# Will this change to a Trainium2 kernel pass its check?

The kernel runs 3 model parts in a row (fnetl, yuan, dsdec) on the 8 cores of one Trainium2 chip. It is written with Tile and Bass and kept as a source tree under src/, which a build step joins into one file. The check builds it, runs it in the instruction-level simulator with the race detector on, and compares the outputs with a reference. The source before the change passes.

## The change

~~~diff
--- a/src/common/kit.py
+++ b/src/common/kit.py
@@ -10,7 +10,7 @@
         self.evacs = 0
     def warm(self, us, bank=7):
         ps = self.ps.take(bank)
-        for _ in range(int(us / 0.22)):
+        for _ in range(int(us / 0.3)):
             self.nc.tensor.matmul(ps[:, :], self.ident[:], self.sb["zeros"][:], start=True, stop=True)
     def evac(self, out, in_, scale=None):
         self.evacs += 1
--- a/src/common/thin_mlp.py
+++ b/src/common/thin_mlp.py
@@ -4,7 +4,7 @@
     return [(b, min(P, half - b)) for b in range(0, half, P)]
 def gate_up(k, shared, w, half, bank):
     ps = k.ps.take(bank)
-    thin.project(k, ps, shared, lambda kt: [w[:, kt, g // 2, (g % 2) * half : (g % 2 + 1) * half] for g in range(GROUPS)])
+    thin.project(k, ps, shared, lambda kt: [w(kt)[:, g // 2, (g % 2) * half : (g % 2 + 1) * half] for g in range(GROUPS)])
     return ps
 def hidden(k, ps, half, rstd, s, hid):
     low, high = slice(0, 64), slice(64, P)
--- a/src/dsdec/config.py
+++ b/src/dsdec/config.py
@@ -10,6 +10,7 @@
 EPS = 1e-6
 SCALE = 0.072168784
 HALF = 342
+EARLY = 4
 PAD = 32
 SHARDS = {
     "dsdec_w_q": (None, SPLIT),
--- a/src/dsdec/finish.py
+++ b/src/dsdec/finish.py
@@ -1,6 +1,6 @@
 from src.common import thin, thin_mlp
 from src.common.types import ALU, GROUPS, P
-from src.dsdec.config import ALL_HEADS, CC, EPS, FIRST, HALF, HEADS, SEQS
+from src.dsdec.config import ALL_HEADS, CC, EARLY, EPS, FIRST, HALF, HEADS, SEQS
 from src.yuan.config import BULK
 def mixed(k, banks):
     nc, drow, cT, mixT = k.nc, k.sb["d.drow"], k.sb["d.cT"], k.sb["d.mixT"]
@@ -27,10 +27,13 @@
     x2, x = k.sb["d.x2"], k.sb["y.y1T"][:, :, BULK:]
     k.nc.vector.tensor_tensor(x2[:], thin.own_sum(k, banks[0]), x, op=ALU.add)
     thin.share(k, x2[:], k.cols["dsdec_g_m own"], ("d.xg", "d.sqt", "d.row"), banks[1])
+def weights(k):
+    first, rest = k.sb["d.wgu0"], k.sb["d.wgu1"]
+    return lambda kt: first[:, kt] if kt < EARLY else rest[:, kt - EARLY]
 def gate_up(k, banks):
     sb = k.sb
     rstd = thin.rstd(k, sb["d.small"], banks[1], EPS)
-    ps = thin_mlp.gate_up(k, sb["land.rows"], sb["d.wgu"], HALF, banks[0])
+    ps = thin_mlp.gate_up(k, sb["land.rows"], weights(k), HALF, banks[0])
     thin_mlp.hidden(k, ps, HALF, rstd, sb["d.s"], sb["d.hid"])
 def down(k, banks):
     sb = k.sb
--- a/src/dsdec/plan.py
+++ b/src/dsdec/plan.py
@@ -2,7 +2,7 @@
 from src.common.steps import STEP
 from src.common.stream import Load, down_parts, gate_up_parts, pieces, tiles
 from src.common.types import BF16, CORES, F32, P
-from src.dsdec.config import CC, HALF, HEADS, KV, LAT, PAD, ROT, ROW, S, SEQS, SI
+from src.dsdec.config import CC, EARLY, HALF, HEADS, KV, LAT, PAD, ROT, ROW, S, SEQS, SI
 BLOCKS = 3
 ROWS = SEQS * PAD
 def bufs():
@@ -25,7 +25,8 @@
         b("uv", (P, CC, HEADS * P), BF16, "sum", "mix"),
         b("turner", (P, P), BF16, "norm1", "query"),
         b("wo", (P, HEADS, 2048), BF16, "query", "mix"),
-        b("wgu", (P, 16, 2, 2 * HALF), BF16, "mix", "end"),
+        b("wgu0", (P, EARLY, 2, 2 * HALF), BF16, "query", "end"),
+        b("wgu1", (P, 16 - EARLY, 2, 2 * HALF), BF16, "mix", "end"),
         b("wd", (P, 2, BLOCKS, 2048), BF16, "mix", "end"),
         b("gc", (SEQS, LAT), BF16, "start", "attend"),
         b("cs", (SEQS, 2, 32), BF16, "start", "attend"),
@@ -81,8 +82,12 @@
     load("wkv", whole("w_kv"), "sum")
     load("uv", heads("w_uv"), "sum")
     cache(2, "query")
-    load("wo", whole("w_o"), "query")
-    load("wgu", lambda t, ins: gate_up_parts(t, ins["dsdec_w_gate"], ins["dsdec_w_up"]), "mix")
+    for half, step in enumerate(("query", "mix")):
+        rows = slice(half * EARLY * P, (EARLY, 16)[half] * P)
+        gate_up = lambda t, ins, rows=rows: gate_up_parts(t, ins["dsdec_w_gate"][rows, :], ins["dsdec_w_up"][rows, :])
+        load(f"wgu{half}", gate_up, step)
+        if half == 0:
+            load("wo", whole("w_o"), step)
     load("wd", lambda t, ins: down_parts(t, ins["dsdec_w_down"], HALF), "mix")
     return out
 
--- a/src/fnetl/mlp.py
+++ b/src/fnetl/mlp.py
@@ -17,8 +17,8 @@
             nc.scalar.activation(out, in_, ACT.Gelu_apprx_tanh, bias=bias)
         yield 1.1
 def down(k, par, banks, send=True):
-    nc, hT, w = k.nc, k.sb["f.hT." + par], k.sb["f.wdn"]
-    part = k.sb["f.part." + par]
+    nc, hT, w, part = k.nc, k.sb["f.hT." + par], k.sb["f.wdn"], k.sb["f.part." + par]
+    held = []
     for j, (first, n) in enumerate(TILES):
         rows = 8 * n
         for h in range(2):
@@ -26,10 +26,18 @@
             for m in range(HK):
                 lhsT = hT[:, m, 8 * first : 8 * first + rows]
                 nc.tensor.matmul(ps[:rows, :], lhsT, w[:, m, h * 512 : (h + 1) * 512], start=m == 0, stop=m == HK - 1)
-            k.evac(part[:rows, j, h * 512 : (h + 1) * 512], ps[:rows, :])
-        if send:
-            scatter(k, par, j)
+            held.append((part[:rows, j, h * 512 : (h + 1) * 512], ps[:rows, :]))
         yield 1.8
+        if j or send:
+            yield from copied(k, par, held, j if send else None)
+    yield from copied(k, par, held, None)
+def copied(k, par, held, tile):
+    if held:
+        while held:
+            k.evac(*held.pop(0))
+        if tile is not None:
+            scatter(k, par, tile)
+        yield 0.01
 def scatter(k, par, j):
     rows = 8 * TILES[j][1]
     part, recv = k.sb["f.part." + par], k.sb["f.recv." + par]
--- a/src/schedule.py
+++ b/src/schedule.py
@@ -1,4 +1,3 @@
-import itertools
 from concourse import bass
 from src.common import exchange, order, setup, vectors
 from src.common.kit import Kit
@@ -33,56 +32,55 @@
     dft.own_rows(k)
     vectors.load_own(k)
     dft.positions(k)
+    vectors.columns(k)
+    vectors.run(k)
 def fnet(k):
     norm1.run(k, dft.features(k))
     k.stream.pump(STEP["norm1"])
-    vectors.columns(k)
     norm1.fold(k, 2)
-    vectors.run(k)
     norm1.residual(k)
     prepare.masks(k)
     prepare.swap(k)
     cache.pads(k)
     cache.rotation(k)
     k.warm(3)
-    fold = prepare.fold(k)
-    order.together(mlp.up(k, "odd", (0, 1, 2, 3)), itertools.islice(fold, 4))
-    order.together(mlp.down(k, "odd", (0, 1, 2, 3)), itertools.islice(fold, 3))
-    order.run(fold)
-    k.stream.pump(STEP["norm2"])
+    order.run(mlp.up(k, "odd", (0, 1, 2, 3)))
+    order.run(mlp.down(k, "odd", (0, 1, 2, 3)))
     order.run(mlp.up(k, "even", FILL))
     norm2.run(k, "odd", norm2.sums(k, "odd", (0, 1)))
     k.filler.add("down.even", mlp.down(k, "even", FILL, send=False))
     k.filler.fill(3.5)
     handover.send(k, (2, 3))
+    order.run(prepare.fold(k))
     k.filler.finish("down.even")
     prepare.tables(k, 0)
-    k.warm(4)
+    k.warm(3)
 def yuan(k):
     qkv.run(k)
     for j in range(3):
         mlp.scatter(k, "even", j)
-    k.stream.pump(STEP["att"])
+    k.stream.pump(STEP["qkv"])
     attend.last_scores(k, 0)
     scored = attend.bulk_scores(k, (4, 5))
     attend.last_mix(k, (1, 2))
     thin_path.project(k, 3)
+    k.stream.pump(STEP["att"])
     order.run(attend.bulk_softmax(k, scored))
     k.nc.scalar.preload_act_table(ACT.Silu)
     k.warm(3)
     k.stream.pump(STEP["o"])
     order.run(attend.bulk_mix(k, scored, (6, 7, 4, 5)))
-    k.filler.add("norm2.even", norm2.even(k, (6, 7)))
     k.filler.add("o.bulk", bulk_o.project(k, FILL))
+    k.filler.fill(1.5)
     thin_path.attended(k, (0, 1))
     k.filler.finish("o.bulk")
+    order.run(norm2.even(k, (6, 7)))
+    order.run(cache.turn_up_keys(k, FILL))
     thin_path.gate_up(k, (2, 3))
-    order.run(cache.turn_up_keys(k, FILL))
     k.stream.pump(STEP["mlp"])
     order.run(cache.turn_cache(k, 0, FILL))
     thin_path.down(k, (0, 1))
-    k.filler.add("sum.bulk", bulk_o.attended(k, (4, 5, 6)))
-    k.filler.finish("sum.bulk")
+    order.run(bulk_o.attended(k, (4, 5, 6)))
     thin_path.finish(k, (2, 3))
 def dsdec(k):
     k.stream.pump(STEP["sum"])
@@ -90,32 +88,32 @@
     query.run(k, (0, 1, 2, 3))
     k.stream.pump(STEP["query"])
     order.run(bulk_mlp.token_norms(k, (4, 5)))
+    k.filler.add("gate_up", bulk_mlp.gate_up(k, FILL))
     order.run(cache.turn_cache(k, 2, FILL))
-    k.filler.add("gate_up", bulk_mlp.gate_up(k, FILL))
-    k.filler.fill(2)
     newtoken.run(k, 3)
     dsdec_attend.queries(k, 0)
+    k.filler.fill(2)
     scored = dsdec_attend.scores(k, 1)
     total = dsdec_attend.soften(k, *scored)
-    k.filler.fill(3)
+    k.filler.fill(2)
     dsdec_attend.flip(k, (0, 3))
     dsdec_attend.mix(k, total, 1)
     k.stream.pump(STEP["mix"])
-    k.filler.fill(3)
+    k.filler.fill(6)
     finish.mixed(k, (0, 2, 3))
     finish.project(k, 1)
-    norm2.store(k, "odd")
-    k.filler.fill(4)
+    k.filler.fill(6)
     finish.attended(k, (0, 2))
-    k.filler.fill(5)
+    k.filler.fill(6)
     finish.gate_up(k, (0, 1))
     k.filler.fill(2)
     finish.down(k, (2, 3))
-    norm2.output(k)
-    k.filler.fill(4)
-    finish.output(k, (0, 1))
     k.filler.finish("gate_up")
     k.filler.add("down", bulk_mlp.down(k, FILL))
+    k.filler.fill(2)
+    norm2.store(k, "odd")
+    finish.output(k, (0, 1))
+    norm2.output(k)
     k.filler.finish("down")
     order.run(bulk_mlp.output(k, (4, 5, 6, 7)))
 
--- a/src/yuan/plan.py
+++ b/src/yuan/plan.py
@@ -9,8 +9,8 @@
         return Buf("y." + name, shape, dtype, STEP[born], STEP[dies], landing, on)
     return [
         b("w3", (P, DK, 3, 256), BF16, "norm1", "qkv"),
-        b("whigh", (P, DK, 3, 256), BF16, "norm1", "down"),
-        b("tmp", (P, 2, 768), F32, "up", "down"),
+        b("whigh", (P, DK, 3, 256), BF16, "norm1", "over"),
+        b("tmp", (P, 2, 2, 768), F32, "down", "over"),
         b("cs", (P, 3, 2, P), BF16, "norm1", "over"),
         b("csT", (P, 2, T), F32, "over", "qkv"),
         b("swap", (P, P), BF16, "norm1", "qkv"),
@@ -30,7 +30,7 @@
         b("mixT", (P, HEADS, T), BF16, "att", "mlp"),
         b("wo", (P, HEADS, 2048), BF16, "norm1", "mlp"),
         b("wgu", (P, 2 * DK, 2, 2 * HALF), BF16, "norm1", "end"),
-        b("wd", (P, 2, BLOCKS, 2048), BF16, "norm2", "end"),
+        b("wd", (P, 2, BLOCKS, 2048), BF16, "qkv", "end"),
         b("small", (P, 2), F32, "mlp", "mlp"),
         b("part", (P, 512), BF16, "att", "sum"),
         b("x2", (P, 2, 32), F32, "o", "query"),
@@ -75,6 +75,6 @@
     load("cs", rotary)
     load("wo", lambda t, ins: pieces(t[:], tiles(ins["yuan_w_o"][:, :])))
     load("wgu", lambda t, ins: gate_up_parts(t, ins["yuan_w_gate"], ins["yuan_w_up"]))
-    load("wd", lambda t, ins: down_parts(t, ins["yuan_w_down"], HALF), "norm2")
+    load("wd", lambda t, ins: down_parts(t, ins["yuan_w_down"], HALF), "qkv")
     return out
 
--- a/src/yuan/prepare.py
+++ b/src/yuan/prepare.py
@@ -3,9 +3,10 @@
 def fold(k):
     nc, w3, high, tmp, gain = k.nc, k.sb["y.w3"], k.sb["y.whigh"], k.sb["y.tmp"], k.cols["yuan_g_a"]
     for d in range(DK):
-        low, part = flat(w3[:, d]), tmp[:, d % 2, :]
-        nc.scalar.mul(part, low, gain[:, d : d + 1])
-        nc.vector.scalar_tensor_tensor(low, flat(high[:, d]), gain[:, DK + d : DK + d + 1], part, op0=ALU.mult, op1=ALU.add)
+        low, up = tmp[:, d % 2, 0, :], tmp[:, d % 2, 1, :]
+        nc.scalar.mul(low, flat(w3[:, d]), gain[:, d : d + 1])
+        nc.scalar.mul(up, flat(high[:, d]), gain[:, DK + d : DK + d + 1])
+        nc.gpsimd.tensor_tensor(flat(w3[:, d]), low, up, op=ALU.add)
         yield 0
 def flat(ap):
     return ap.rearrange("p m n -> p (m n)")
--- a/src/yuan/thin_path.py
+++ b/src/yuan/thin_path.py
@@ -17,7 +17,7 @@
 def gate_up(k, banks):
     sb = k.sb
     rstd = thin.rstd(k, sb["y.small"], banks[1], EPS)
-    ps = thin_mlp.gate_up(k, sb["land.rows"], sb["y.wgu"], HALF, banks[0])
+    ps = thin_mlp.gate_up(k, sb["land.rows"], lambda kt: sb["y.wgu"][:, kt], HALF, banks[0])
     thin_mlp.hidden(k, ps, HALF, rstd, sb["y.s"], sb["y.hid"])
 def down(k, banks):
     sb = k.sb
~~~

## Review

The diff moves calls in src/schedule.py, among them prepare.fold, norm2.even and norm2.store. This look reads the first 80 lines of the old schedule: which calls stand between the STEP pumps, and what is the order before the change?

~~~text
$ cat -n src/schedule.py | sed -n '1,80p'
1	import itertools
2	from concourse import bass
3	from src.common import exchange, order, setup, vectors
4	from src.common.kit import Kit
5	from src.common.steps import STEP
6	from src.common.types import ACT
7	from src.dsdec import attend as dsdec_attend
8	from src.dsdec import cache, finish, newtoken, query
9	from src.dsdec import plan as dsdec_plan
10	from src.fnetl import dft, handover, mlp, norm1, norm2
11	from src.fnetl import plan as fnetl_plan
12	from src.yuan import attend, bulk_mlp, bulk_o, prepare, qkv, thin_path
13	from src.yuan import plan as yuan_plan
14	FILL = (4, 5, 6, 7)
15	def run(tc, ins, outs):
16	    bufs = setup.bufs() + vectors.bufs() + fnetl_plan.bufs() + yuan_plan.bufs() + dsdec_plan.bufs()
17	    loads = fnetl_plan.loads() + yuan_plan.loads() + dsdec_plan.loads()
18	    with tc.sbuf_pool(name="arena", bufs=1) as sbuf, tc.psum_pool(name="banks", bufs=1) as psum:
19	        k = Kit(tc, ins, outs, sbuf, psum, bufs, loads)
20	        k.bass, k.filler = bass, order.Filler()
21	        k.out_landings = {**norm2.landings(k.nc), **bulk_mlp.landings(k.nc)}
22	        landings = k.sb.landings() + [t[:, :, :] for t in k.out_landings.values()]
23	        dft.pads(k)
24	        k.stream.pump(STEP["start"])
25	        with exchange.opened(tc, landings) as k.ex, tc.manual_schedule():
26	            begin(k)
27	            fnet(k)
28	            yuan(k)
29	            dsdec(k)
30	def begin(k):
31	    setup.run(k)
32	    dft.tables(k)
33	    dft.own_rows(k)
34	    vectors.load_own(k)
35	    dft.positions(k)
36	def fnet(k):
37	    norm1.run(k, dft.features(k))
38	    k.stream.pump(STEP["norm1"])
39	    vectors.columns(k)
40	    norm1.fold(k, 2)
41	    vectors.run(k)
42	    norm1.residual(k)
43	    prepare.masks(k)
44	    prepare.swap(k)
45	    cache.pads(k)
46	    cache.rotation(k)
47	    k.warm(3)
48	    fold = prepare.fold(k)
49	    order.together(mlp.up(k, "odd", (0, 1, 2, 3)), itertools.islice(fold, 4))
50	    order.together(mlp.down(k, "odd", (0, 1, 2, 3)), itertools.islice(fold, 3))
51	    order.run(fold)
52	    k.stream.pump(STEP["norm2"])
53	    order.run(mlp.up(k, "even", FILL))
54	    norm2.run(k, "odd", norm2.sums(k, "odd", (0, 1)))
55	    k.filler.add("down.even", mlp.down(k, "even", FILL, send=False))
56	    k.filler.fill(3.5)
57	    handover.send(k, (2, 3))
58	    k.filler.finish("down.even")
59	    prepare.tables(k, 0)
60	    k.warm(4)
61	def yuan(k):
62	    qkv.run(k)
63	    for j in range(3):
64	        mlp.scatter(k, "even", j)
65	    k.stream.pump(STEP["att"])
66	    attend.last_scores(k, 0)
67	    scored = attend.bulk_scores(k, (4, 5))
68	    attend.last_mix(k, (1, 2))
69	    thin_path.project(k, 3)
70	    order.run(attend.bulk_softmax(k, scored))
71	    k.nc.scalar.preload_act_table(ACT.Silu)
72	    k.warm(3)
73	    k.stream.pump(STEP["o"])
74	    order.run(attend.bulk_mix(k, scored, (6, 7, 4, 5)))
75	    k.filler.add("norm2.even", norm2.even(k, (6, 7)))
76	    k.filler.add("o.bulk", bulk_o.project(k, FILL))
77	    thin_path.attended(k, (0, 1))
78	    k.filler.finish("o.bulk")
79	    thin_path.gate_up(k, (2, 3))
80	    order.run(cache.turn_up_keys(k, FILL))
~~~

The old order has prepare.fold before handover.send at lines 48-57 and norm2.even queued at line 75 ahead of o.bulk. The diff changes lifetimes of y.whigh, y.tmp and y.wd in src/yuan/plan.py. Which tiles share the landing or the steps there, and for how long does each live?

~~~text
$ cat -n src/yuan/plan.py | sed -n '1,80p'
1	from src.common.arena import Buf
2	from src.common.steps import STEP
3	from src.common.stream import Load, down_parts, gate_up_parts, pieces, tiles
4	from src.common.types import BF16, CORES, F32, P
5	from src.yuan.config import BULK, DK, HALF, HEADS, SLOT, T, TILES
6	BLOCKS = 3
7	def bufs():
8	    def b(name, shape, dtype, born, dies, landing=False, on=""):
9	        return Buf("y." + name, shape, dtype, STEP[born], STEP[dies], landing, on)
10	    return [
11	        b("w3", (P, DK, 3, 256), BF16, "norm1", "qkv"),
12	        b("whigh", (P, DK, 3, 256), BF16, "norm1", "down"),
13	        b("tmp", (P, 2, 768), F32, "up", "down"),
14	        b("cs", (P, 3, 2, P), BF16, "norm1", "over"),
15	        b("csT", (P, 2, T), F32, "over", "qkv"),
16	        b("swap", (P, P), BF16, "norm1", "qkv"),
17	        b("rope", (P, 3, T), F32, "qkv", "o"),
18	        b("plain", (P, 2, T), BF16, "qkv", "qkv"),
19	        b("turned", (P, 2, 2, T), F32, "qkv", "qkv"),
20	        b("in", (P, CORES, SLOT // 2), F32, "start", "o", True),
21	        b("vin", (P, DK, T), BF16, "qkv", "qkv"),
22	        b("qT", (P, HEADS, T), BF16, "qkv", "o"),
23	        b("kT", (P, HEADS, T), BF16, "qkv", "o"),
24	        b("v", (P, 3, HEADS * P), BF16, "qkv", "o"),
25	        b("mask", (P, P + 64), BF16, "norm1", "o"),
26	        b("p", (P, 2, T), F32, "att", "o"),
27	        b("pn", (P, 5, T), BF16, "att", "o"),
28	        b("pT", (P, 2, 4 * P), BF16, "att", "o"),
29	        b("stat", (P, 16), F32, "att", "o"),
30	        b("mixT", (P, HEADS, T), BF16, "att", "mlp"),
31	        b("wo", (P, HEADS, 2048), BF16, "norm1", "mlp"),
32	        b("wgu", (P, 2 * DK, 2, 2 * HALF), BF16, "norm1", "end"),
33	        b("wd", (P, 2, BLOCKS, 2048), BF16, "norm2", "end"),
34	        b("small", (P, 2), F32, "mlp", "mlp"),
35	        b("part", (P, 512), BF16, "att", "sum"),
36	        b("x2", (P, 2, 32), F32, "o", "query"),
37	        b("xg", (P, 2, 32), BF16, "o", "query"),
38	        b("sqt", (P, 2, 32), BF16, "o", "query"),
39	        b("row", (1, 32), F32, "o", "query"),
40	        b("s", (P, HALF), BF16, "mlp", "mlp"),
41	        b("hid", (P, HALF), BF16, "mlp", "mlp"),
42	        b("hidT", (P, BLOCKS, 64), BF16, "mlp", "sum"),
43	        b("resT", (P, 2, T), BF16, "qkv", "sum"),
44	        b("partb", (P, 16, BULK), BF16, "o", "sum"),
45	        b("partd", (P, 16, BULK), BF16, "end", "end"),
46	        b("recvb", (P, CORES, 2, BULK), BF16, "start", "sum", on="land.bulk1"),
47	        b("x2T", (P, 2, BULK), F32, "sum", "end"),
48	        b("x2g", (P, 2, BULK), BF16, "sum", "query"),
49	        b("sq", (P, 2, BULK), BF16, "sum", "sum"),
50	        b("ssrow", (1, BULK), F32, "sum", "query"),
51	        b("ss", (CORES, BULK), F32, "start", "attend", True),
52	        b("xall", (P, CORES, 2, BULK), BF16, "start", "end", on="land.bulk0"),
53	        b("tok", (P, 4), F32, "attend", "attend"),
54	        b("diag", (P, 3, P), F32, "attend", "attend"),
55	        b("r2", (P, BULK), F32, "attend", "end"),
56	        b("gs", (P, 2, 2, BULK), BF16, "attend", "end"),
57	        b("hb", (P, 2 * BLOCKS, BULK), BF16, "attend", "end"),
58	        b("recvd", (P, CORES, 2, BULK), BF16, "start", "end", on="land.bulk1"),
59	        b("y1T", (P, 2, T), BF16, "sum", "end"),
60	        b("rows", (P, 3, 256), BF16, "end", "end"),
61	    ]
62	def loads():
63	    out = []
64	    def load(buf, parts, step="norm1"):
65	        out.append(Load("y." + buf, parts, STEP[step]))
66	    def qkv(half):
67	        rows = slice(half * DK * P, (half + 1) * DK * P)
68	        return lambda t, ins: [(t[:, :, i, :], tiles(ins["yuan_" + n][rows, :])) for i, n in enumerate(("w_q", "w_k", "w_v"))]
69	    def rotary(t, ins):
70	        tables = [(i, ins["yuan_" + n]) for i, n in enumerate(("cos", "sin"))]
71	        full = [(t[:, :2, i, :64], table[: 2 * P, :].rearrange("(t p) f -> p t f", p=P)) for i, table in tables]
72	        return full + [(t[: T - 2 * P, 2, i, :64], table[2 * P :, :]) for i, table in tables]
73	    load("w3", qkv(0))
74	    load("whigh", qkv(1))
75	    load("cs", rotary)
76	    load("wo", lambda t, ins: pieces(t[:], tiles(ins["yuan_w_o"][:, :])))
77	    load("wgu", lambda t, ins: gate_up_parts(t, ins["yuan_w_gate"], ins["yuan_w_up"]))
78	    load("wd", lambda t, ins: down_parts(t, ins["yuan_w_down"], HALF), "norm2")
79	    return out
~~~

This look starts from Buf and STEP in the src/yuan/plan.py hunk and from the banks that kit.warm takes. Where are the steps numbered, and where are tiles placed, banks taken and fillers run in src/common?

~~~text
$ grep -rnE '^(def|class|STEP|    def|        def) ?|STEP = |"(over|qkv|norm2|up|down|attend|mix|query)",' src/common
src/common/kit.py:4:class Kit:
src/common/kit.py:5:    def __init__(self, tc, ins, outs, sbuf, psum, bufs, loads):
src/common/kit.py:11:    def warm(self, us, bank=7):
src/common/kit.py:15:    def evac(self, out, in_, scale=None):
src/common/arena.py:7:class Buf:
src/common/arena.py:18:    def bytes(self):
src/common/arena.py:23:def fit(bufs):
src/common/arena.py:35:def place(bufs):
src/common/arena.py:49:class Arena:
src/common/arena.py:50:    def __init__(self, pool, bufs):
src/common/arena.py:52:    def open(self, name):
src/common/arena.py:57:    def view(self, b):
src/common/arena.py:66:    def landings(self):
src/common/banks.py:2:class Banks:
src/common/banks.py:3:    def __init__(self, pool):
src/common/banks.py:5:    def take(self, bank, cols=512, dtype=F32, rows=P, banks=1):
src/common/banks.py:10:    def ring(self, *banks):
src/common/banks.py:13:    def next(self, banks, **kw):
src/common/banks.py:15:    def flip(self, banks, cols=1024, rows=P):
src/common/stream.py:5:def pieces(dst, src):
src/common/stream.py:10:def tiles(ap):
src/common/stream.py:12:def down_parts(t, w, half):
src/common/stream.py:18:def gate_up_parts(t, gate, up):
src/common/stream.py:21:class Load:
src/common/stream.py:25:class Stream:
src/common/stream.py:26:    def __init__(self, kit, loads):
src/common/stream.py:29:    def pump(self, step):
src/common/order.py:2:class Filler:
src/common/order.py:3:    def __init__(self):
src/common/order.py:5:    def add(self, name, job):
src/common/order.py:7:    def fill(self, us):
src/common/order.py:15:    def finish(self, name):
src/common/order.py:18:def run(job):
src/common/order.py:21:def together(*jobs):
src/common/setup.py:7:def bufs():
src/common/setup.py:22:def run(k):
src/common/setup.py:33:def selections(k):
src/common/consts.py:2:def identity(nc, tile, n=P):
src/common/consts.py:7:def modulo(nc, out, ident, period):
src/common/steps.py:2:STEP = {name: i for i, name in enumerate(ORDER)}
(74 lines in all)
~~~

src/yuan/plan.py gives y.recvb and y.recvd the shared place land.bulk1, and y.xall the place land.bulk0; the printed grep puts place and fit in src/common/arena.py. How does the arena place two tiles, and what turns a shared address into a wait when a tile dies?

~~~text
$ cat -n src/common/arena.py | sed -n '1,72p'
1	import math
2	from dataclasses import dataclass
3	from concourse import mybir
4	SBUF_BYTES = 212_800
5	ALIGN = 64
6	@dataclass
7	class Buf:
8	    name: str
9	    shape: tuple
10	    dtype: object
11	    born: int
12	    dies: int
13	    landing: bool = False
14	    on: str = ""
15	    at: int = 0
16	    offset: int = -1
17	    @property
18	    def bytes(self):
19	        n = mybir.dt.size(self.dtype)
20	        for d in self.shape[1:]:
21	            n *= d
22	        return -(-n // ALIGN) * ALIGN
23	def fit(bufs):
24	    placed = []
25	    for b in bufs:
26	        rivals = sorted((o for o in placed if o.born <= b.dies and b.born <= o.dies), key=lambda o: o.offset)
27	        at = 0
28	        for o in rivals:
29	            if at + b.bytes <= o.offset:
30	                break
31	            at = max(at, o.offset + o.bytes)
32	        b.offset = at
33	        placed.append(b)
34	    return max(b.offset + b.bytes for b in placed)
35	def place(bufs):
36	    own = [b for b in bufs if not b.on]
37	    size = [math.sqrt(b.bytes) * (b.dies - b.born + 2) for b in own]
38	    best, seed = SBUF_BYTES + 1, 1
39	    for attempt in range(400):
40	        keys = []
41	        for s in size:
42	            seed = seed * 1103515245 + 12345 & 0x7FFFFFFF
43	            keys.append(s * (1 + attempt / 200 * (seed / 0x7FFFFFFF - 0.5)))
44	        used = fit([b for _, b in sorted(zip(keys, own), key=lambda x: (-x[0], x[1].name))])
45	        if used <= SBUF_BYTES:
46	            return {b.name: b for b in bufs}
47	        best = min(best, used)
48	    raise AssertionError(f"the buffers do not fit: {best} bytes at best")
49	class Arena:
50	    def __init__(self, pool, bufs):
51	        self.pool, self.plan, self.live = pool, place(bufs), {}
52	    def open(self, name):
53	        if name not in self.live:
54	            b = self.plan[name]
55	            self.live[name] = self.view(b) if b.on else self.pool.tile(list(b.shape), b.dtype, name=name, tag=name, offset=b.offset)
56	        return self.live[name]
57	    def view(self, b):
58	        base, n = self.open(b.on), 1
59	        for d in b.shape[1:]:
60	            n *= d
61	        flat = base[: b.shape[0], b.at : b.at + n]
62	        names = [f"d{i}" for i in range(1, len(b.shape))]
63	        sizes = dict(zip(names[1:], b.shape[2:]))
64	        return flat.rearrange(f"p ({' '.join(names)}) -> p {' '.join(names)}", **sizes)
65	    __getitem__ = open
66	    def landings(self):
67	        return [self.open(b.name)[:] for b in self.plan.values() if b.landing]
~~~

The step names in the two plan hunks need their order, and the stream that pump drives needs its guard. What is the order of the steps, how do pump, Filler and Banks act, and which generator items does fill take?

~~~text
$ grep -rnE '^ORDER|^ *"|def |yield|pump|\.us|budget|next\(|while|dma|queue|sched|take|step' src/common/s
grep: src/common/s: No such file or directory
~~~

The diff moves norm2.even behind bulk_o.project, and down.even copies are now delayed. This look starts from norm2 in src/schedule.py: which tiles, banks, sends and waits stand in src/fnetl/norm2.py?

~~~text
$ grep -rnE . src/fnetl/norm2.py
1:from src.common import norms
2:from src.common.types import BF16
3:from src.fnetl.config import BASE, D, EPS, HALF, TILES
4:def own(par):
5:    return slice(BASE[par], BASE[par] + HALF)
6:def sums(k, par, banks):
7:    recv, out = k.sb["f.recv." + par], []
8:    for h, bank in enumerate(banks):
9:        ps = k.ps.take(bank)
10:        for j, (_, n) in enumerate(TILES):
11:            rhs = recv[: 8 * n, j, h * 512 : (h + 1) * 512]
12:            k.nc.tensor.matmul(ps[own(par), :], k.select[: 8 * n, j, :], rhs, start=j == 0, stop=j == len(TILES) - 1)
13:        out.append(ps[own(par), :])
14:    return out
15:def run(k, par, parts):
16:    nc, rows = k.nc, own(par)
17:    v, y, res, small, affine = (k.sb["f." + n] for n in ("v2", "y", "res", "small", "affine2"))
18:    mean, rstd = norms.added_stats(k, v[rows, :], parts, res[rows, :], small[rows, 16:32], EPS)
19:    norms.centered_gain(nc, v[rows, :], v[rows, :], mean, affine[rows, 0, :])
20:    norms.scaled_bias(nc, y[rows, :], v[rows, :], rstd, affine[rows, 1, :])
21:def landings(nc):
22:    return {par: nc.dram_tensor("f_out_" + par, [8, HALF, D], BF16) for par in BASE}
23:def store(k, par):
24:    k.ex.gather(k.out_landings[par][:, :, :], k.sb["f.y"][own(par), :], "R q d -> S R q d")
25:def output(k):
26:    rows = k.outs[0][:, :].rearrange("(r q two) d -> two r q d", q=HALF, two=2)
27:    for par in BASE:
28:        k.nc.sync.dma_start(out=rows[1 if par == "odd" else 0], in_=k.out_landings[par][:, :, :])
29:def even(k, banks):
30:    run(k, "even", sums(k, "even", banks))
31:    yield 1.4
32:    store(k, "even")
33:    yield 0.1
~~~

The function fit in src/common/arena.py lets tiles share an offset unless born and dies overlap, so a use after dies is the risk; src/fnetl/norm2.py lines 6-20 use f.recv, f.v2, f.y, f.res, f.small and f.affine2. The fifth result, a grep on a mistyped folder, showed nothing about pump and Filler. Until which step do the f tiles in src/fnetl/plan.py live?

~~~text
$ cat -n src/fnetl/plan.py | sed -n '1,60p'
1	from src.common import vectors
2	from src.common.arena import Buf
3	from src.common.steps import STEP
4	from src.common.stream import Load, pieces, tiles
5	from src.common.types import BF16, F32, P
6	from src.fnetl.config import BASE, DK, HALF, HK, ROWS, T, TI, TILES, TOKENS
7	X1 = {"odd": ("land.bulk0", 0), "even": ("land.bulk0", 3072)}
8	X2 = {"odd": ("land.bulk1", 0), "even": ("land.bulk0", 0)}
9	def bufs():
10	    def b(name, shape, dtype, born, dies, on=("", 0)):
11	        return Buf("f." + name, shape, dtype, STEP[born], STEP[dies], on=on[0], at=on[1])
12	    out = [
13	        b("rows", (ROWS, 2, T), BF16, "start", "dft"),
14	        *(b(f"x{i}", (P, 1024), BF16, "start", "dft") for i in range(TI)),
15	        b("xres", (ROWS, 1024), BF16, "start", "norm1"),
16	        b("tT", (P, TI, 2 * ROWS), BF16, "start", "dft"),
17	        b("aT", (P, DK, 2 * ROWS), BF16, "dft", "dft"),
18	        *(b(f"{n}{i}", (P, 2, 1024), BF16, "start", "dft") for n in ("cosd", "sind") for i in range(DK // 2)),
19	        b("gain1", (ROWS, 1024), BF16, "start", "norm1"),
20	        b("affine2", (ROWS, 2, 1024), BF16, "start", "o"),
21	        b("bias", (ROWS, 1024), F32, "start", "norm1"),
22	        b("wup", (P, DK, 512), BF16, "start", "down"),
23	        b("wdn", (P, HK, 1024), BF16, "start", "norm2"),
24	        b("v", (ROWS, 1024), F32, "norm1", "norm1"),
25	        b("xhat", (ROWS, 1024), BF16, "norm1", "norm1"),
26	        b("res", (ROWS, 1024), F32, "norm1", "o"),
27	        b("src1", (P, 2, DK, HALF), BF16, "norm1", "down"),
28	        b("small", (P, 64), F32, "norm1", "o"),
29	        b("bup", (P, HK), F32, "dft", "down"),
30	        b("shift", (P, DK), BF16, "dft", "norm1"),
31	        b("v2", (ROWS, 1024), F32, "norm2", "o"),
32	        b("y", (ROWS, 1024), BF16, "norm2", "gate"),
33	        b("over", (P, 200), F32, "norm2", "over"),
34	        b("diag", (HALF, HALF), F32, "norm2", "over"),
35	    ]
36	    for par in BASE:
37	        out += [
38	            b("x1T." + par, (P, 8, DK, HALF), BF16, "start", "down", on=X1[par]),
39	            b("hT." + par, (P, HK, TOKENS), BF16, "up", "norm2"),
40	            b("part." + par, (P, len(TILES), 1024), BF16, "down", "att"),
41	            b("recv." + par, (P, len(TILES), 1024), BF16, "start", "over", on=X2[par]),
42	        ]
43	    return out
44	def rows_of(ap, parity):
45	    return ap.rearrange("(r two) d -> two r d", two=2)[parity]
46	def loads():
47	    out = []
48	    def load(buf, parts):
49	        out.append(Load("f." + buf, parts, STEP["start"]))
50	    def own_tables(t, ins):
51	        tables = enumerate((ins["fnetl_cos_t"], ins["fnetl_sin_t"]))
52	        return [
53	            (t[base : base + HALF, i, :], rows_of(table[:, :], 1 if par == "odd" else 0))
54	            for i, table in tables
55	            for par, base in BASE.items()
56	        ]
57	    load("rows", own_tables)
58	    for i in range(TI):
59	        load(f"x{i}", lambda t, ins, i=i: [(t[:], ins["fnetl_x"][i * P : (i + 1) * P, :])])
60	    out.extend(vectors.loads())
~~~

f.recv.even lies on land.bulk0 from element 0 (src/fnetl/plan.py lines 8 and 41), as does y.xall; f.y dies at step gate. Hazards: norm2.even reads f.recv.even after o.bulk, perhaps after a peer writes y.xall; norm2.store reads f.y after down has begun; y.whigh, y.tmp and y.wd move; counts and banks. When does src/yuan/bulk_o.py, called around that hunk, send?

~~~text
$ cat -n src/yuan/bulk_o.py | sed -n '1,60p'
1	from src.common.types import ACT, CORES, P
2	from src.yuan.config import BULK, HEADS
3	def project(k, banks):
4	    nc, mixT, wo, part = k.nc, k.sb["y.mixT"], k.sb["y.wo"], k.sb["y.partb"]
5	    for m in range(16):
6	        ps = k.ps.next(banks, cols=BULK)
7	        for h in range(HEADS):
8	            nc.tensor.matmul(ps[:, :], wo[:, h, m * P : (m + 1) * P], mixT[:, h, :BULK], start=h == 0, stop=h == HEADS - 1)
9	        k.evac(part[:, m, :], ps[:, :])
10	        yield 0.3
11	    k.ex.scatter(k.sb["y.recvb"][:], part[:], "R p (S m) t -> S p R m t")
12	    yield 0
13	def own_sum(k, recv, m, bank, extra=None):
14	    ps = k.ps.take(bank, cols=BULK)
15	    for r in range(CORES):
16	        k.nc.tensor.matmul(ps[:, :], k.ident[:], recv[:, r, m, :], start=r == 0, stop=extra is None and r == CORES - 1)
17	    if extra is not None:
18	        k.nc.tensor.matmul(ps[:, :], k.ident[:], extra, start=False, stop=True)
19	    return ps
20	def attended(k, banks):
21	    nc, x2T, x2g, sq = k.nc, k.sb["y.x2T"], k.sb["y.x2g"], k.sb["y.sq"]
22	    for m in range(2):
23	        ps = own_sum(k, k.sb["y.recvb"], m, banks[m], k.sb["y.resT"][:, m, :BULK])
24	        gain = k.cols["yuan_g_m own"][:, m : m + 1]
25	        nc.vector.tensor_scalar_mul(x2g[:, m, :], ps[:, :], gain)
26	        nc.scalar.activation(sq[:, m, :], ps[:, :], ACT.Square)
27	        nc.vector.tensor_copy(x2T[:, m, :], ps[:, :])
28	        yield 1.2
29	    sums = k.ps.take(banks[2], cols=BULK, rows=1)
30	    for m in range(2):
31	        nc.tensor.matmul(sums[:, :], k.sb["one_bf"][:], sq[:, m, :], start=m == 0, stop=m == 1)
32	    nc.scalar.copy(k.sb["y.ssrow"][:], sums[:, :])
33	    yield 0.3
34	    k.ex.gather(k.sb["y.ss"][:], k.sb["y.ssrow"][:], "R p t -> S (R p) t")
35	    k.ex.gather(k.sb["y.xall"][:], x2g[:], "R p m t -> S p R m t")
36	    yield 0
~~~

Whether a peer's write to y.xall waits for this core's read of f.recv.even is still open. It starts from exchange, imported in src/schedule.py line 3 and opened at line 25. Which semaphores does each send use, which engine issues it, and does a sender wait for the receiver's readiness?

~~~text
$ cat -n src/common/exchange.py | sed -n '1,80p'
1	from contextlib import contextmanager
2	from src.common.types import ALL
3	SEMS = 40
4	class Exchange:
5	    def __init__(self, cc):
6	        self.cc, self.free = cc, list(cc.sems)
7	    def gather(self, dst, src, pattern):
8	        self.send([(dst, src)], repeat=pattern)
9	    def scatter(self, dst, src, pattern):
10	        self.send([(dst, src)], rearrange=pattern)
11	    def send(self, pairs, **pattern):
12	        arrived = self.free.pop(0)
13	        inc = sum(self.cc.remote_dma_broadcast_einops(dst, src, remote_sem=arrived, **pattern) for dst, src in pairs)
14	        self.cc.wait_inc(arrived, inc, acquire=[dst for dst, _ in pairs])
15	@contextmanager
16	def opened(tc, landings):
17	    with tc.collective(replica_groups=ALL, sems=SEMS, shared_outs=landings) as cc:
18	        yield Exchange(cc)
~~~

src/common/exchange.py lines 11-14 give each send a fresh semaphore with a wait behind it; no readiness wait stands in those lines. For the f.y hazard the open point is the order of steps: which tiles begin after step gate, and where does gate stand against mix, over and end?

~~~text
$ grep -rnE '^ORDER|^    "start|"gate"|"end", "end"|"gate_up"|STEP\["|"mix", "(end|mix)"|"(down|over|norm2)", "|, "over"\)' src
src/schedule.py:24:        k.stream.pump(STEP["start"])
src/schedule.py:38:    k.stream.pump(STEP["norm1"])
src/schedule.py:52:    k.stream.pump(STEP["norm2"])
src/schedule.py:65:    k.stream.pump(STEP["att"])
src/schedule.py:73:    k.stream.pump(STEP["o"])
src/schedule.py:81:    k.stream.pump(STEP["mlp"])
src/schedule.py:88:    k.stream.pump(STEP["sum"])
src/schedule.py:91:    k.stream.pump(STEP["query"])
src/schedule.py:94:    k.filler.add("gate_up", bulk_mlp.gate_up(k, FILL))
src/schedule.py:103:    k.stream.pump(STEP["mix"])
src/schedule.py:117:    k.filler.finish("gate_up")
src/common/setup.py:8:    end = STEP["end"]
src/common/setup.py:11:        Buf("select", (P, len(TILES), HALF), BF16, 0, STEP["o"]),
src/common/steps.py:1:ORDER = "start dft norm1 up down norm2 over qkv att o mlp sum query attend mix gate last end".split()
src/common/vectors.py:23:    end = STEP["end"]
src/common/vectors.py:25:        Buf("vrow", (P, 1024), BF16, 0, STEP["norm1"]),
src/common/vectors.py:26:        Buf("vsel", (P, 5, P), BF16, 0, STEP["norm1"]),
src/common/vectors.py:27:        Buf("vecs", (TOTAL, P), BF16, 0, STEP["norm1"]),
src/common/vectors.py:28:        Buf("vown", (2 * len(OWN), P), BF16, 0, STEP["norm1"]),
src/fnetl/plan.py:31:        b("v2", (ROWS, 1024), F32, "norm2", "o"),
src/fnetl/plan.py:32:        b("y", (ROWS, 1024), BF16, "norm2", "gate"),
src/fnetl/plan.py:33:        b("over", (P, 200), F32, "norm2", "over"),
src/fnetl/plan.py:34:        b("diag", (HALF, HALF), F32, "norm2", "over"),
src/fnetl/plan.py:40:            b("part." + par, (P, len(TILES), 1024), BF16, "down", "att"),
src/fnetl/plan.py:49:        out.append(Load("f." + buf, parts, STEP["start"]))
src/dsdec/plan.py:28:        b("wgu", (P, 16, 2, 2 * HALF), BF16, "mix", "end"),
src/dsdec/plan.py:29:        b("wd", (P, 2, BLOCKS, 2048), BF16, "mix", "end"),
src/dsdec/plan.py:32:        b("xg", (P, 2, 32), BF16, "gate", "end"),
src/dsdec/plan.py:33:        b("sqt", (P, 2, 32), BF16, "gate", "end"),
src/dsdec/plan.py:34:        b("row", (1, 32), F32, "gate", "end"),
src/dsdec/plan.py:54:        b("cT", (P, CC, SEQS * 16), BF16, "mix", "mix"),
src/dsdec/plan.py:56:        b("part", (P, 512), BF16, "mix", "end"),
src/dsdec/plan.py:57:        b("x2", (P, 2, 32), F32, "gate", "end"),
src/yuan/plan.py:14:        b("cs", (P, 3, 2, P), BF16, "norm1", "over"),
src/yuan/plan.py:15:        b("csT", (P, 2, T), F32, "over", "qkv"),
src/yuan/plan.py:33:        b("wd", (P, 2, BLOCKS, 2048), BF16, "norm2", "end"),
src/yuan/plan.py:45:        b("partd", (P, 16, BULK), BF16, "end", "end"),
src/yuan/plan.py:60:        b("rows", (P, 3, 256), BF16, "end", "end"),
~~~

The remote hazard on land.bulk0 depends on what wait_inc, called at line 14 of src/common/exchange.py, holds back. Where is it defined in the libraries, which engine carries the wait, and is the order of sends kept behind it?

~~~text
$ grep -rnE 'wait_inc|def remote_dma_broadcast|class Collective|def collective|acquire|shared_outs' lib/concourse
(library or docs, not printed)
~~~

The steps run mix, gate, last, end, so f.y may share an offset with y.partd. Between o.bulk's scatter and the gather to y.xall, which sends and landing reads stand in thin_path, and who opens y.partd?

~~~text
$ grep -rnE 'k\.ex\.|thin\.(share|own_sum|rstd)\(|thin_mlp\.down|y\.(xall|partd)"|land\.[a-z0-9]+"|^def (down|gate_up|attended|project|share|own_sum|finish|scatter_sum)' src
src/common/stream.py:12:def down_parts(t, w, half):
src/common/stream.py:18:def gate_up_parts(t, gate, up):
src/common/setup.py:12:        Buf("land.parts", (P, CORES, thin.WIDTH), BF16, 0, end, landing=True),
src/common/setup.py:13:        Buf("land.rows", (P, CORES, 2, thin.T), BF16, 0, end, landing=True),
src/common/setup.py:14:        Buf("land.squares", (CORES, thin.T), F32, 0, end, landing=True),
src/common/thin_mlp.py:5:def gate_up(k, shared, w, half, bank):
src/common/thin_mlp.py:21:def down(k, hidT, w, half, bank):
src/common/thin.py:10:def project(k, ps, shared, columns, kts=range(KT)):
src/common/thin.py:19:    k.ex.scatter(k.sb["land.parts"][:], part[:], "R p (S c) -> S p R c")
src/common/thin.py:20:def own_sum(k, bank):
src/common/thin.py:21:    ps, parts = k.ps.take(bank, cols=2 * T), k.sb["land.parts"]
src/common/thin.py:28:def share(k, x, gain, bufs, bank):
src/common/thin.py:32:    k.ex.gather(k.sb["land.rows"][:], xg[:], "R p m t -> S p R m t")
src/common/thin.py:38:    k.ex.gather(k.sb["land.squares"][:], row[:], "R p t -> S (R p) t")
src/common/thin.py:40:    ps, squares = k.ps.take(bank, cols=2), k.sb["land.squares"]
src/fnetl/norm1.py:38:    k.ex.gather(k.sb["f.x1T." + par][:], k.sb["f.src1"][:, list(BASE).index(par)], "R p k t -> S p R k t")
src/fnetl/handover.py:19:    k.ex.gather(k.sb["y.in"][:], src[:], "R p n -> S p R n")
src/fnetl/norm2.py:24:    k.ex.gather(k.out_landings[par][:, :, :], k.sb["f.y"][own(par), :], "R q d -> S R q d")
src/fnetl/mlp.py:19:def down(k, par, banks, send=True):
src/fnetl/mlp.py:36:    k.ex.scatter(recv[:rows, j, :], part[:rows, j, :], "R (S q) n -> S (R q) n")
src/fnetl/plan.py:7:X1 = {"odd": ("land.bulk0", 0), "even": ("land.bulk0", 3072)}
src/fnetl/plan.py:8:X2 = {"odd": ("land.bulk1", 0), "even": ("land.bulk0", 0)}
src/dsdec/query.py:14:    thin.project(k, ps, sb["land.rows"], columns(k))
src/dsdec/query.py:15:    rstd = thin.rstd(k, sb["d.small"], banks[1], EPS)
src/dsdec/query.py:19:    k.ex.scatter(sb["d.kvrow"][:], sb["d.kvn"][96 + FIRST :, :], "R (S b) n -> S b R n")
src/dsdec/query.py:30:    k.ex.scatter(sb["d.qrow"][:], qsrc[FIRST:, :, :], "R (S b) h n -> S (b R h) n")
src/dsdec/finish.py:18:def project(k, bank):
src/dsdec/finish.py:26:def attended(k, banks):
src/dsdec/finish.py:28:    k.nc.vector.tensor_tensor(x2[:], thin.own_sum(k, banks[0]), x, op=ALU.add)
src/dsdec/finish.py:29:    thin.share(k, x2[:], k.cols["dsdec_g_m own"], ("d.xg", "d.sqt", "d.row"), banks[1])
src/dsdec/finish.py:30:def gate_up(k, banks):
src/dsdec/finish.py:32:    rstd = thin.rstd(k, sb["d.small"], banks[1], EPS)
src/dsdec/finish.py:33:    ps = thin_mlp.gate_up(k, sb["land.rows"], sb["d.wgu"], HALF, banks[0])
src/dsdec/finish.py:35:def down(k, banks):
src/dsdec/finish.py:38:    thin.reduce(k, thin_mlp.down(k, sb["d.hidT"], sb["d.wd"], HALF, banks[1]), sb["d.part"])
src/dsdec/finish.py:41:    nc.vector.tensor_tensor(y[:], thin.own_sum(k, banks[0]), k.sb["d.x2"][:], op=ALU.add)
src/dsdec/finish.py:46:    k.ex.gather(every[:], rows[FIRST:, :], "R t n -> S t R n")
src/dsdec/attend.py:69:    k.ex.send(pairs, rearrange="R (S h) n -> S (R h) n")
src/yuan/bulk_mlp.py:24:def gate_up(k, banks):
src/yuan/bulk_mlp.py:40:def down(k, banks):
(64 lines in all)
~~~

The printed lines of src/common/thin.py show a scatter into land.parts and gathers into land.rows and land.squares, and no printed line shows a readiness wait for y.xall; the opener of y.partd was not shown. Library collective internals, Banks and thin_path stay unread. What does the check report for the changed kernel?

## Verdict

1. The change runs norm2.even after o.bulk instead of queueing it before.
2. norm2.even reads f.recv.even (norm2.py 7-12). That tile is a view of land.bulk0 from element 0 (fnetl/plan.py 8, 41), as is y.xall (yuan/plan.py 52). Each peer writes its slot of y.xall here in bulk_o.attended, line 35.
3. Before, the sums preceded the projection matmuls on the tensor engine. The y.recvb scatter (bulk_o.py 11) needs those matmuls, and a peer's x2g needs that scatter. This ordered the read before peers' writes.
4. Now the scatter precedes the read. A peer can receive it, sum it (bulk_o.py 23) and send y.xall. Its thin gate_up likely needs only land.rows and land.squares, shared in thin_path.attended before norm2.even. The later land.parts scatter is likely read only in thin_path.finish, after the y.xall send. exchange.py 11-14 shows no readiness wait. Nothing seen orders read and write.
5. Each send takes its own semaphore (exchange.py 12), so no shared count was seen.
6. Open: f.y dies at gate, while norm2.store of odd now follows the start of down, whose y.partd is born at end; an overlap depends on offsets not computed. y.whigh, y.tmp, y.wd, d.wgu0, PSUM banks in mlp.down, and total size also remain open.
7. The remote overwrite weighs most: data race.

Forecast: data race.

## The check

~~~text
tile_stack_fnetl_yuan_dsdec.py: 38 modules, 1609 lines
E   concourse.bass_interp.WorkerRaceCondition: Worker process crashed during simulation: 1 (exit code 1), 2 (exit code 1), 3 (exit code 1), 4 (exit code 1), 5 (exit code 1), 7 (exit code 1), 8 (exit code 1)
E   Worker 1 raised bass_rust.RaceCondition: Multi-core race on land.bulk0_103: prior op issued by core 0, current op issued by core 2 (detected on core 0)
E   WRITE(land.bulk0_103) without proper synchronization with prior op READ(land.bulk0_103) which is core 0 PE instruction #901, but this WRITE is only synchronized with core 0 PE instructions through #897.
E   Prior Instruction I-1124 :  PE Matmult wait:S[DMAHOSTGEN0_88]>=48 out=[dt.float32@ps6_89_1122_set+32768:[[512, 40], [1, 512]]] in=[dt.bfloat16@land.bulk0_103_set+1024:[[5632, 128], [1, 512]], dt.bfloat16@select_209_set+40:[[120, 128], [1, 40]]] start_tensor_calc=False stop_tensor_calc=False tile_size=(128, 64) tile_position=(0, 64) ldweights=False  update:S[PE_88]++1 layer=timed_kernel
E   Current Instruction I-1354 :  PL RemoteDMABroadcastHostgenTriggerAnt wait:S[DMAHOSTGEN1_88]>=64 out=[dt.bfloat16@land.bulk0_103_set:[[5632, 128], [1, 4608]]] in=[dt.bfloat16@y.x2g_1319_set:[[576, 128], [1, 576]]] contiguous_bytes=1152 remote_sem=141 remote_sem_name=collective_16_88 local_sem_update=SyncUpdate(sync_type='semaphore', id=175, ant_name='DMAHOSTGEN1_88', update_mode='sem-add-imm', update_value=16, update_reg=None) src_stride_d=0 src_stride_i=262144 src_stride_j=0 dst_stride_s=1152 dst_stride_i=262144 dst_stride_j=0 dim_i=128 dim_j=1 dst_shared=False cce=0 cce_dtype=0 replica_group_size=8 port_peer_only=False  layer=timed_kernel
E   Prior READ AP: PhysicalAccessPattern(ap=[[5632, 128], [1, 512]], offset=1024, dtype=dt.bfloat16, dynamic_ap_info=None, memref='land.bulk0_103', memsetref='land.bulk0_103_set', shape_register=None, bass_ap=None)
E   Current WRITE AP: PhysicalAccessPattern(ap=[[5632, 128], [1, 576]], offset=1152, dtype=dt.bfloat16, dynamic_ap_info=None, memref='land.bulk0_103', memsetref='land.bulk0_103_set', shape_register=None, bass_ap=None)
E   Shadow view of prior READ:1015
E   Shadow view of current WRITE:1319
E   Prior Instruction Traceback:
E     File "test_sim_stack_fnetl_yuan_dsdec.py", line 1161, in test_tile_stack_fnetl_yuan_dsdec
E       _rtest()
E     File "test_sim_stack_fnetl_yuan_dsdec.py", line 867, in test_tile_stack_fnetl_yuan_dsdec
E       _ret = tile_stack_fnetl_yuan_dsdec_kernel(tc, ins, outs)
E     File "src/main.py:8, in tile_stack_fnetl_yuan_dsdec_kernel
E       schedule__run(tc, ins, outs)
E     File "src/schedule.py:27, in schedule__run
E       schedule__yuan(k)
E     File "src/schedule.py:77, in schedule__yuan
E       common_order__run(fnetl_norm2__even(k, (6, 7)))
E     File "src/common/order.py:19, in common_order__run
E       for _ in job:
E     File "src/fnetl/norm2.py:30, in fnetl_norm2__even
E       fnetl_norm2__run(k, "even", fnetl_norm2__sums(k, "even", banks))
E     File "src/fnetl/norm2.py:12, in fnetl_norm2__sums
E       k.nc.tensor.matmul(ps[fnetl_norm2__own(par), :], k.select[: 8 * n, j, :], rhs, start=j == 0, stop=j == len(fnetl_config__TILES) - 1)
E   Current Instruction Traceback:
E     File "test_sim_stack_fnetl_yuan_dsdec.py", line 1161, in test_tile_stack_fnetl_yuan_dsdec
E       _rtest()
E     File "test_sim_stack_fnetl_yuan_dsdec.py", line 867, in test_tile_stack_fnetl_yuan_dsdec
E       _ret = tile_stack_fnetl_yuan_dsdec_kernel(tc, ins, outs)
E     File "src/main.py:8, in tile_stack_fnetl_yuan_dsdec_kernel
E       schedule__run(tc, ins, outs)
E     File "src/schedule.py:27, in schedule__run
E       schedule__yuan(k)
E     File "src/schedule.py:83, in schedule__yuan
E       common_order__run(yuan_bulk_o__attended(k, (4, 5, 6)))
E     File "src/common/order.py:19, in common_order__run
E       for _ in job:
E     File "src/yuan/bulk_o.py:35, in yuan_bulk_o__attended
...
E       trigger = self.tc.nc.gpsimd.remote_dma_broadcast_einops(
E     File "concourse/bass.py", line 830, in remote_dma_broadcast_einops
E   (The other workers' errors are in this exception's `raised`, and on stderr.)
1 failed
~~~

## Finding the cause

The race detector names the predicted pair: the read in sums, src/fnetl/norm2.py line 12, on core 0, and core 2's write from src/yuan/bulk_o.py line 35. How do the changed lines 66 to 84 of src/schedule.py order norm2.even, o.bulk and the thin path?

~~~text
$ cat -n src/schedule.py | sed -n '56,119p'
56	    prepare.tables(k, 0)
57	    k.warm(3)
58	def yuan(k):
59	    qkv.run(k)
60	    for j in range(3):
61	        mlp.scatter(k, "even", j)
62	    k.stream.pump(STEP["qkv"])
63	    attend.last_scores(k, 0)
64	    scored = attend.bulk_scores(k, (4, 5))
65	    attend.last_mix(k, (1, 2))
66	    thin_path.project(k, 3)
67	    k.stream.pump(STEP["att"])
68	    order.run(attend.bulk_softmax(k, scored))
69	    k.nc.scalar.preload_act_table(ACT.Silu)
70	    k.warm(3)
71	    k.stream.pump(STEP["o"])
72	    order.run(attend.bulk_mix(k, scored, (6, 7, 4, 5)))
73	    k.filler.add("o.bulk", bulk_o.project(k, FILL))
74	    k.filler.fill(1.5)
75	    thin_path.attended(k, (0, 1))
76	    k.filler.finish("o.bulk")
77	    order.run(norm2.even(k, (6, 7)))
78	    order.run(cache.turn_up_keys(k, FILL))
79	    thin_path.gate_up(k, (2, 3))
80	    k.stream.pump(STEP["mlp"])
81	    order.run(cache.turn_cache(k, 0, FILL))
82	    thin_path.down(k, (0, 1))
83	    order.run(bulk_o.attended(k, (4, 5, 6)))
84	    thin_path.finish(k, (2, 3))
85	def dsdec(k):
86	    k.stream.pump(STEP["sum"])
87	    order.run(cache.turn_cache(k, 1, FILL))
88	    query.run(k, (0, 1, 2, 3))
89	    k.stream.pump(STEP["query"])
90	    order.run(bulk_mlp.token_norms(k, (4, 5)))
91	    k.filler.add("gate_up", bulk_mlp.gate_up(k, FILL))
92	    order.run(cache.turn_cache(k, 2, FILL))
93	    newtoken.run(k, 3)
94	    dsdec_attend.queries(k, 0)
95	    k.filler.fill(2)
96	    scored = dsdec_attend.scores(k, 1)
97	    total = dsdec_attend.soften(k, *scored)
98	    k.filler.fill(2)
99	    dsdec_attend.flip(k, (0, 3))
100	    dsdec_attend.mix(k, total, 1)
101	    k.stream.pump(STEP["mix"])
102	    k.filler.fill(6)
103	    finish.mixed(k, (0, 2, 3))
104	    finish.project(k, 1)
105	    k.filler.fill(6)
106	    finish.attended(k, (0, 2))
107	    k.filler.fill(6)
108	    finish.gate_up(k, (0, 1))
109	    k.filler.fill(2)
110	    finish.down(k, (2, 3))
111	    k.filler.finish("gate_up")
112	    k.filler.add("down", bulk_mlp.down(k, FILL))
113	    k.filler.fill(2)
114	    norm2.store(k, "odd")
115	    finish.output(k, (0, 1))
116	    norm2.output(k)
117	    k.filler.finish("down")
118	    order.run(bulk_mlp.output(k, (4, 5, 6, 7)))
~~~

The printed traceback runs norm2.even through src/common/order.py line 19, while o.bulk runs in the filler. How do add, fill and finish order queued jobs, so that a job queued first is emitted before the next one?

~~~text
$ cat -n src/common/order.py | sed -n '1,30p'
1	from collections import deque
2	class Filler:
3	    def __init__(self):
4	        self.jobs, self.done = deque(), set()
5	    def add(self, name, job):
6	        self.jobs.append((name, job))
7	    def fill(self, us):
8	        while us > 0 and self.jobs:
9	            name, job = self.jobs[0]
10	            try:
11	                us -= next(job)
12	            except StopIteration:
13	                self.done.add(name)
14	                self.jobs.popleft()
15	    def finish(self, name):
16	        while name not in self.done:
17	            self.fill(0.01)
18	def run(job):
19	    for _ in job:
20	        pass
21	def together(*jobs):
22	    jobs = list(jobs)
23	    while jobs:
24	        for job in list(jobs):
25	            if next(job, None) is None:
26	                jobs.remove(job)
~~~

Filler.fill takes jobs in queue order, and order.run at src/schedule.py line 77 stands after finish of o.bulk at line 76, whose last item is the scatter to y.recvb. Does running norm2.even between thin_path.attended and that finish order the reads before the peers' writes to y.xall?

The message names a write to land.bulk0 by core 2, the y.xall gather at src/yuan/bulk_o.py line 35, against core 0's tensor-engine read of f.recv.even at src/fnetl/norm2.py line 12. The write is ordered with core 0's tensor engine through instruction 897, while the read is 901. Core 2 computes y.x2g after core 0's y.recvb scatter, which waits for the projection matmuls. The change put norm2.even at src/schedule.py line 77, behind finish of o.bulk at line 76, so the read follows the last matmul that the scatter needs. Fill(1.5) at line 74 takes five items of 0.3, leaving eleven of the sixteen blocks. Running norm2.even before line 76 puts its reads ahead of those blocks' matmuls on the same engine, and thus ahead of the scatter.

~~~diff
--- a/src/schedule.py
+++ b/src/schedule.py
@@ -73,8 +73,8 @@
     k.filler.add("o.bulk", bulk_o.project(k, FILL))
     k.filler.fill(1.5)
     thin_path.attended(k, (0, 1))
+    order.run(norm2.even(k, (6, 7)))
     k.filler.finish("o.bulk")
-    order.run(norm2.even(k, (6, 7)))
     order.run(cache.turn_up_keys(k, FILL))
     thin_path.gate_up(k, (2, 3))
     k.stream.pump(STEP["mlp"])
~~~

The race on land.bulk0 goes away, because the y.recvb scatter now waits for matmuls issued after the reads of f.recv.even. The check likely passes; the late odd store of f.y beside y.partd stays the main open risk.

~~~text
tile_stack_fnetl_yuan_dsdec.py: 38 modules, 1609 lines
Relative error of output 0 in the simulator: 2.918e-03
Relative error of output 1 in the simulator: 5.867e-03
Relative error of output 2 in the simulator: 6.548e-03
1 passed
~~~

The fix was run again with one part left out at a time (lines of the changed kernel):
- src/schedule.py:76: needed; without it: E   concourse.bass_interp.WorkerRaceCondition: Worker process crashed during simulation: 1 (exit code 1), 2 (exit code 1), 4 (exit code 1), 5 (exit code 1), 6 (exit code 1), 7 (exit code 1)
- src/schedule.py:77: needed; without it: E   concourse.bass_interp.WorkerRaceCondition: Worker process crashed during simulation: 1 (exit code 1), 2 (exit code 1), 3 (exit code 1), 4 (exit code 1), 6 (exit code 1), 7 (exit code 1), 8 (exit c

## Why

f.recv.even and y.xall both lie on land.bulk0 from element 0 (src/fnetl/plan.py, src/yuan/plan.py). A peer's y.xall gather sends y.x2g, computed from y.recvb, and core 0's scatter into y.recvb needs its projection matmuls. The change ran norm2.even after finish of o.bulk, so the reads in src/fnetl/norm2.py line 12 came behind those matmuls. The detector found core 2's gather, src/yuan/bulk_o.py line 35, ordered with core 0's PE instructions only through 897; the read was 901. With norm2.even moved ahead of that finish, the check passed.

In this kernel, the y.xall write raced with reads placed after all of o.bulk's matmuls, and the check passed with them ahead of at least the last eleven blocks' matmuls.

Read before the verdict: src/schedule.py:1-80, src/yuan/plan.py:1-80, src/common/arena.py:1-72, src/fnetl/plan.py:1-60, src/yuan/bulk_o.py:1-60, src/common/exchange.py:1-80.
